# Will this change to a Trainium2 kernel pass its check?

The kernel runs 3 model parts in a row (olmo, olmoed, whisper) on the 8 cores of one Trainium2 chip. It is written with Tile and Bass and kept as a source tree under src/, which a build step joins into one file. The check builds it, runs it in the instruction-level simulator with the race detector on, and compares the outputs with a reference. The source before the change passes.

## The change

~~~diff
--- a/src/common/plan.py
+++ b/src/common/plan.py
@@ -24,7 +24,7 @@
 y_rows 256 olmo.join olmoed.join 2
 own_cols 512 olmo.mlp olmoed.sums
 th 2048 olmo.mlp olmoed.experts
-hid_rows 1024 olmo.mlp olmoed.experts 2
+hid_rows 1024 olmo.mlp olmoed.experts 3
 box0 4096 all.first all.last
 box1 4096 all.first all.last
 box2 4096 all.first all.last
--- a/src/olmo/plan.py
+++ b/src/olmo/plan.py
@@ -10,7 +10,7 @@
 g_m2 512 all.first join
 g_m2_rows 512 join olmoed.experts
 xT0 4096 qkv join
-xT1 4096 qkv join1
+xT1 4096 qkv mlp
 rope_same 4096 qkv qkv1
 rope_other 4096 qkv qkv1
 qk_stat0 32 qkv qkv
@@ -42,18 +42,18 @@
 y_sq0 512 proj join
 y_own0 512 proj join
 y_sum0 32 proj join
-y_sq1 512 proj1 join1
-y_own1 512 proj1 join1
-y_sum1 32 proj1 join1
-scaled 1024 join join1
-x1T0 1024 join proj1 4
-x1T1 1024 join1 olmoed.proj 4
-hid0 2048 mlp join1
-hid1 2048 join1 olmoed.proj
-part0 1024 proj1 finish 4
+y_sq1 512 proj1 mlp
+y_own1 512 proj1 mlp
+y_sum1 32 proj1 mlp
+scaled 1024 join mlp
+x1T0 1024 join mlp 4
+x1T1 1024 mlp olmoed.proj 4
+hid0 2048 mlp finish
+hid1 2048 mlp olmoed.proj
+part0 1024 mlp finish 4
 part1 1024 finish olmoed.experts 4
-x1_own0 512 proj1 finish
-x1_own1 512 join1 olmoed.experts
+x1_own0 512 mlp finish
+x1_own1 512 mlp olmoed.experts
 z_part 32 finish olmoed.finish 2
 z_base 32 finish olmoed.finish 2
 z_root 32 finish olmoed.finish 2
--- a/src/schedule.py
+++ b/src/schedule.py
@@ -77,17 +77,17 @@
         k.stream.forget("olmo_o")
         k.stream.run(1)
     with k.stage("olmo", "mlp"):
-        rows = [m0.first_block(i) for i in range(2)]
-        own = [own_rows(k, "x1_own0", m0.x1T)]
+        rows = [m0.first_block(0)]
+        m1 = mlp.Mlp(k, c1, join.join(k, c1, xT[1]))
+        k.filler.add("mlp1 block", m1.block(0))
+        k.filler.finish("mlp1 block")
+        rows.append(m0.first_block(1))
+        own = [own_rows(k, f"x1_own{m.ch.tb}", m.x1T) for m in (m0, m1)]
         for i in range(2):
             m0.flip(i, rows[i])
         with k.stage("olmoed", "enter"):
             small["olmoed"]["g_a_rows"] = k.sb("g_a_rows", [P, 256], BF)
             spread_rows(k, small["olmoed"]["g_a_rows"][:], small["olmoed"]["g_a"][:])
-        m1 = mlp.Mlp(k, c1, join.join(k, c1, xT[1]))
-        k.filler.add("mlp1 block", m1.block(0))
-        k.filler.finish("mlp1 block")
-        own.append(own_rows(k, "x1_own1", m1.x1T))
         k.stream.run(3)
         m0.first_down()
         k.filler.add("mlp1", m1.rest())
--- a/src/stages.py
+++ b/src/stages.py
@@ -1,6 +1,6 @@
 STAGES = [
     "all.first",
-    *(f"olmo.{s}" for s in ("enter", "qkv", "qkv1", "attend", "attend1", "proj", "join", "mlp", "proj1", "join1", "finish")),
+    *(f"olmo.{s}" for s in ("enter", "qkv", "qkv1", "attend", "attend1", "proj", "join", "proj1", "mlp", "finish")),
     *(f"olmoed.{s}" for s in ("enter", "qkv", "attend", "proj", "join", "experts", "sums", "finish")),
     *(f"whisper.{s}" for s in ("enter", "selfattn", "selfout", "cross", "crossout", "mlp", "down")),
     "all.last",
~~~

## Review

The change reorders the mlp stage in src/schedule.py, drops the join1 stage, and enlarges the copies of hid_rows. The first question is what the stages around src/schedule.py line 77 do in order before the change.

~~~text
$ cat -n src/schedule.py | sed -n '1,80p'
1	from contextlib import ExitStack
2	import concourse.bass as bass
3	from concourse import mybir
4	from src.common import attention, plan as plan_all, qkv
5	from src.common.kernel import Kernel
6	from src.common.owners import own_rows, spread_rows
7	from src.common.proj import project_out
8	from src.common.rope import make_tables
9	from src.common.slots import cut
10	from src.common.types import BF, Chain, P
11	from src.olmo import enter, finish, join, mlp, plan as olmo_plan
12	from src.olmo.config import CFG as OLMO
13	from src.olmoed import enter as e_enter, experts, finish as e_finish, join as e_join, plan as olmoed_plan
14	from src.olmoed.config import CFG as OLMOED
15	from src.whisper import enter as w_enter, heads, mlp as w_mlp, plan as whisper_plan, residual
16	from src.whisper.config import CFG as WHISPER
17	from src.whisper.crossattn import cross_attention
18	from src.whisper.memory import Memory
19	from src.whisper.selfattn import self_attention
20	from src.whisper.vectors import Vectors
21	PLANS = {"all": plan_all.BUFFERS, "olmo": olmo_plan.BUFFERS, "olmoed": olmoed_plan.BUFFERS, "whisper": whisper_plan.BUFFERS}
22	ORDERED = {mybir.EngineType.PE, mybir.EngineType.Activation, mybir.EngineType.DVE, mybir.EngineType.Pool, mybir.EngineType.SP}
23	ROWS = "R (j i) c -> S (R i) (j c)"
24	def small_loads(k, small, vec):
25	    olmoed_plan.load_vectors(k, OLMOED, small["olmoed"])
26	    vec.load()
27	def olmo(k, small, vec):
28	    c0, c1 = Chain(OLMO, 0), Chain(OLMO, 1)
29	    k.stream.run(7)
30	    small_loads(k, small, vec)
31	    k.sp_pid()
32	    w = {n: cut(k.stream.get(f"olmo_{n}"), 16, 256) for n in "qkv"}
33	    with k.stage("olmo", "qkv"):
34	        k.warm(3000)
35	        xT = [enter.flip_prompt(k, small["olmo"]["x"][0], 0)]
36	        tables = make_tables(k, OLMO, small["olmo"]["gain"], small["olmo"]["turn"])
37	        h0 = lambda kt: xT[0][:, kt]
38	        h1 = lambda kt: xT[1][:, kt]
39	        stat = [k.sb(f"qk_stat{tb}", [P, 2]) for tb in range(2)]
40	        rows = k.sb("k_rows", [P, 2 * P])
41	        k.warm(2000)
42	        tq = qkv.turned(k, c0, 0, qkv.project(k, h0, w["q"]), stat[0], tables)
43	        k.warm(1500)
44	        tk = qkv.turned(k, c0, 1, qkv.project(k, h0, w["k"]), stat[0], tables)
45	        qkv.send_stat(k, c0, stat[0])
46	        xT.append(enter.flip_prompt(k, small["olmo"]["x"][1], 1))
47	        q1 = qkv.project(k, h1, w["q"])
48	        qT, kT = zip(attention.flip_both(k, c0, tq, tk))
49	        k1 = qkv.project(k, h1, w["k"])
50	    with k.stage("olmo", "qkv1"):
51	        tq, tk = qkv.turned(k, c1, 0, q1, stat[1], tables), qkv.turned(k, c1, 1, k1, stat[1], tables)
52	        qkv.send_stat(k, c1, stat[1])
53	        v = [qkv.values(k, c0, h0, w["v"])]
54	        k.warm(1500)
55	    with k.stage("olmo", "attend"):
56	        attention.mix(k, c0, attention.exponentials(k, c0, qT[0], kT, rows), v)
57	        w["o"] = cut(k.stream.get("olmo_o"), 16, 256)
58	    with k.stage("olmo", "attend1"):
59	        q1T, k1T = attention.flip_both(k, c1, tq, tk)
60	        v.append(qkv.values(k, c1, h1, w["v"]))
61	        exps = attention.exponentials(k, c1, q1T, [kT[0], k1T], rows)
62	        k.stream.forget("olmo_q", "olmo_k", "olmo_v")
63	    with k.stage("olmo", "proj"):
64	        k.warm(1000)
65	        join.send_output(k, c0, project_out(k, c0, w["o"]), small["olmo"]["g_a2"])
66	        k.stream.run(1, after=k.exchange.arrival["mixes0"])
67	    with k.stage("olmo", "attend1"):
68	        attention.mix(k, c1, exps, v)
69	    with k.stage("olmo", "join"):
70	        k.warm(1500)
71	        gain = k.sb("g_m2_rows", [P, 256], BF)
72	        spread_rows(k, gain[:], small["olmo"]["g_m2"][:])
73	        m0 = mlp.Mlp(k, c0, join.join(k, c0, xT[0]))
74	        k.stream.run(13, after=k.exchange.arrival["y_sums0"])
75	    with k.stage("olmo", "proj1"):
76	        join.send_output(k, c1, project_out(k, c1, w["o"]), small["olmo"]["g_a2"])
77	        k.stream.forget("olmo_o")
78	        k.stream.run(1)
79	    with k.stage("olmo", "mlp"):
80	        rows = [m0.first_block(i) for i in range(2)]
~~~

The change reorders the mlp stage in src/schedule.py after line 77. The question for these lines is what follows the mlp stage, and which stages open after it.

~~~text
$ cat -n src/schedule.py | sed -n '80,150p'
80	        rows = [m0.first_block(i) for i in range(2)]
81	        own = [own_rows(k, "x1_own0", m0.x1T)]
82	        for i in range(2):
83	            m0.flip(i, rows[i])
84	        with k.stage("olmoed", "enter"):
85	            small["olmoed"]["g_a_rows"] = k.sb("g_a_rows", [P, 256], BF)
86	            spread_rows(k, small["olmoed"]["g_a_rows"][:], small["olmoed"]["g_a"][:])
87	        m1 = mlp.Mlp(k, c1, join.join(k, c1, xT[1]))
88	        k.filler.add("mlp1 block", m1.block(0))
89	        k.filler.finish("mlp1 block")
90	        own.append(own_rows(k, "x1_own1", m1.x1T))
91	        k.stream.run(3)
92	        m0.first_down()
93	        k.filler.add("mlp1", m1.rest())
94	    with k.stage("olmo", "finish"):
95	        k.fill(4000)
96	        x2 = finish.finish(k, c0, own[0], gain)
97	        k.stream.run(1, after=k.exchange.arrival["parts0"])
98	        return x2, m1, lambda: second_block(k, c1, own[1], gain)
99	def second_block(k, ch, own, gain):
100	    with k.stage("olmo", "finish1"):
101	        x2 = finish.finish(k, ch, own, gain)
102	        k.exchange.gather("y0_rows1", x2[:], ROWS, j=8, i=16)
103	def olmoed(k, small, vec, memory, x2, m1, second):
104	    c = Chain(OLMOED, 0)
105	    with k.stage("olmoed", "enter"):
106	        e_enter.send_input(k, OLMOED, x2, small["g_a_rows"])
107	        tables = make_tables(k, OLMOED, small["gain"], small["turn"])
108	        k.fill(6500)
109	        hT = e_enter.receive_input(k)
110	        h = lambda kt: hT[:, kt]
111	        k.stream.run(2, after=k.exchange.arrival["hT"])
112	    w = {n: cut(k.stream.get(f"olmoed_{n}"), 16, 256) for n in "qkvo"}
113	    with k.stage("olmoed", "qkv"):
114	        stat, rows = k.sb("qk_stat", [P, 2]), k.sb("k_rows", [P, P])
115	        tq = qkv.turned(k, c, 0, qkv.project(k, h, w["q"]), stat, tables)
116	        tk = qkv.turned(k, c, 1, qkv.project(k, h, w["k"]), stat, tables)
117	        qkv.send_stat(k, c, stat)
118	        e_enter.send_raw(k, x2)
119	        v = qkv.values(k, c, h, w["v"])
120	        qT, kT = attention.flip_both(k, c, tq, tk)
121	        k.fill(3000)
122	    with k.stage("olmoed", "attend"):
123	        attention.mix(k, c, attention.exponentials(k, c, qT, [kT], rows), [v])
124	        k.stream.forget("olmoed_q", "olmoed_k", "olmoed_v")
125	        k.stream.run(1, after=k.exchange.arrival["qk_stats"])
126	        k.fill(4500)
127	    with k.stage("olmoed", "proj"):
128	        e_join.send_residual(k, c, project_out(k, c, w["o"]))
129	        k.stream.forget("olmoed_o")
130	        k.stream.run(1, after=k.exchange.arrival["mixes"])
131	        k.fill(5000)
132	        k.filler.finish("mlp1")
133	    with k.stage("olmoed", "join"):
134	        x1T, h2T = e_join.join(k, c, small["g_m"])
135	        k.stream.run(7, after=k.exchange.arrival["y_sums"])
136	    with k.stage("olmoed", "experts"):
137	        m1.send_all()
138	        with k.stage("whisper", "enter"):
139	            vec.prepare()
140	        k.exchange.gather("y0_rows0", x2[:], ROWS, j=8, i=16)
141	        hid = experts.experts(k, OLMOED, h2T, small["gates_bf"], {2: second})
142	    with k.stage("olmoed", "sums"):
143	        k.stream.run(4)
144	        experts.sums(k, OLMOED, hid)
145	        memory.add_chunks(k, WHISPER, vec, range(4))
146	        x1_own = own_rows(k, "x1_own", x1T)
147	    with k.stage("olmoed", "finish"):
148	        k.fill(7000)
149	        x3 = e_finish.finish(k, x1_own)
150	        k.stream.run(2, after=k.exchange.arrival["parts"])
~~~

The change touches plans under src/ and the stage list. The question is which files make up src/, so that the placement code and the mlp code can be opened next.

~~~text
$ wc -l src/*
    1 src/NAME
  206 src/build.py
   49 src/common/arena.py
   54 src/common/attention.py
   25 src/common/banks.py
   24 src/common/boxes.py
   31 src/common/consts.py
   20 src/common/exchange.py
   20 src/common/filler.py
   31 src/common/gated.py
   49 src/common/kernel.py
   20 src/common/norms.py
    4 src/common/order.py
   32 src/common/owners.py
    5 src/common/pe.py
   62 src/common/pipeline.py
   41 src/common/plan.py
   15 src/common/proj.py
   33 src/common/qkv.py
   27 src/common/rope.py
   18 src/common/slots.py
   41 src/common/stream.py
   14 src/common/types.py
    6 src/main.py
    4 src/olmo/config.py
   12 src/olmo/enter.py
   12 src/olmo/finish.py
   25 src/olmo/join.py
   43 src/olmo/mlp.py
   82 src/olmo/plan.py
    5 src/olmoed/config.py
   21 src/olmoed/enter.py
   23 src/olmoed/experts.py
    7 src/olmoed/finish.py
   22 src/olmoed/join.py
   65 src/olmoed/plan.py
  216 src/schedule.py
   23 src/shards.py
    7 src/stages.py
   12 src/whisper/config.py
   55 src/whisper/crossattn.py
   29 src/whisper/enter.py
   29 src/whisper/heads.py
   50 src/whisper/memory.py
   37 src/whisper/mlp.py
   87 src/whisper/plan.py
   35 src/whisper/residual.py
   37 src/whisper/selfattn.py
   42 src/whisper/vectors.py
 1808 total
~~~

The file list shows src/olmo/mlp.py with 43 lines, and lines 79-93 of src/schedule.py show the mlp stage, where m0.first_block(1) would now follow the mlp1 block. What do first_block, flip, block, first_down and rest of src/olmo/mlp.py allocate and issue?

~~~text
$ cat -n src/olmo/mlp.py | sed -n '1,43p'
1	from src.common.gated import flip_hidden, gated, partial_sums, send_piece
2	from src.common.slots import cut
3	from src.common.types import BF, P
4	class Mlp:
5	    def __init__(self, k, ch, x1T):
6	        self.k, self.ch, self.x1T = k, ch, x1T
7	        with k.stage("olmo", "mlp"):
8	            self.hid = k.sb(f"hid{ch.tb}", [P, 8, P], BF)
9	    def slots(self, which, i):
10	        return [self.k.stream.get(f"olmo_{which}{i}{h}") for h in range(2)]
11	    def new_parts(self):
12	        with self.k.stage("olmo", "down"):
13	            return [self.k.sb(f"part{self.ch.tb}", [P, 512], BF) for _ in range(4)]
14	    def flip(self, i, rows):
15	        flip_hidden(self.k, self.hid[:, 4 * i : 4 * i + 4], rows)
16	    def send(self, n, part):
17	        send_piece(self.k, f"parts{self.ch.tb}", part, n)
18	    def first_block(self, i):
19	        return self.k.pipeline.gated(self.x1T, self.slots("gate", i), self.slots("up", i), 0.5)
20	    def first_down(self):
21	        self.k.pipeline.partial_sums(self.new_parts(), self.hid, [self.k.stream.get(f"olmo_down{u}") for u in range(4)], self.send)
22	    def block(self, i):
23	        k = self.k
24	        def weight(which):
25	            w = [cut(s, 8, 512) for s in self.slots(which, i)]
26	            return lambda kt: w[kt // 8][:, kt % 8]
27	        rows = yield from gated(k, lambda kt: self.x1T[kt // 4][:, kt % 4], weight("gate"), weight("up"), 0.5)
28	        k.stream.forget(*(f"olmo_{w}{i}{h}" for w in ("gate", "up") for h in range(2)))
29	        yield 300
30	        self.flip(i, rows)
31	        yield 300
32	    def down(self):
33	        k = self.k
34	        self.parts = self.new_parts()
35	        w = [cut(k.stream.get(f"olmo_down{u}"), 2, 2048) for u in range(4)]
36	        yield from partial_sums(k, self.parts, self.hid, lambda kt: w[kt // 2][:, kt % 2], 8)
37	        k.stream.forget(*(f"olmo_down{u}" for u in range(4)))
38	    def rest(self):
39	        for part in (self.block(1), self.down()):
40	            yield from part
41	    def send_all(self):
42	        for n, part in enumerate(self.parts):
43	            self.send(n, part)
~~~

Lines 7-43 of src/olmo/mlp.py show that hid is allocated in the constructor, that first_block runs through k.pipeline.gated without a flip, and that block flips inside and forgets its weights. What does src/common/pipeline.py issue on which engines, and what does it wait for?

~~~text
$ cat -n src/common/pipeline.py | sed -n '1,62p'
1	from src.common.types import ACT, ALU, BF, P
2	def whole(tiles):
3	    return [t.tensor.ap() for t in tiles]
4	class Pipeline:
5	    def __init__(self, k):
6	        self.k, self.turn = k, 0
7	        names = ("gate0", "gate1", "up0", "up1", "act", "mid", "out")
8	        self.sets = [{n: k.tc.alloc_semaphore(f"pipe_{n}_{i}") for n in names} for i in range(2)]
9	        self.sums = {n: k.tc.alloc_semaphore(f"sums_{n}") for n in ("mm0", "mm1", "last", "out0", "out1", "out2", "out3")}
10	    def products(self, out, hT, slot, half):
11	        w = slot[:].rearrange("p (k c) -> p k c", k=8)
12	        for i in range(8):
13	            kt = 8 * half + i
14	            mm = self.k.nc.tensor.matmul(out[:], hT[kt // 4][:, kt % 4], w[:, i], start=kt == 0, stop=kt == 15)
15	        return mm
16	    def gated(self, hT, gate, up, half, column=None):
17	        k, nc = self.k, self.k.nc
18	        s = self.sets[self.turn % 2]
19	        self.turn += 1
20	        acc = [k.ps("mm", [P, 512]) for _ in range(2)]
21	        for name, slot, out, h in (("gate0", gate[0], acc[0], 0), ("gate1", gate[1], acc[0], 1), ("up0", up[0], acc[1], 0)):
22	            with k.tc.tile_critical(name=name, done={(s[name], 1): whole([slot, out, *hT[2 * h : 2 * h + 2]])}):
23	                self.products(out, hT, slot, h).then_inc(s[name], 1)
24	        th, hid = k.sb("th", [P, 512]), k.sb("hid_rows", [P, 512], BF)
25	        used, factor = [*acc, th, hid], half
26	        if column is not None:
27	            used, factor = [*used, half], half[:, column : column + 1]
28	        done = {(s["up1"], 1): whole([up[1], *hT[2:4]]), (s["act"], 1): [], (s["mid"], 1): [], (s["out"], 1): whole(used)}
29	        with k.tc.tile_critical(name="gated", done=done):
30	            self.products(acc[1], hT, up[1], 1).then_inc(s["up1"], 1)
31	            nc.scalar.activation(th[:], acc[0][:], ACT.Tanh, scale=0.5).then_inc(s["act"], 1)
32	            nc.vector.wait_ge(s["act"], 1)
33	            nc.vector.scalar_tensor_tensor(th[:], th[:], 1.0, acc[0][:], ALU.add, ALU.mult).then_inc(s["mid"], 1)
34	            nc.vector.wait_ge(s["mid"], 1)
35	            nc.vector.wait_ge(s["up1"], 1)
36	            nc.vector.scalar_tensor_tensor(hid[:], th[:], factor, acc[1][:], ALU.mult, ALU.mult).then_inc(s["out"], 1)
37	        return hid
38	    def partial_sums(self, parts, hid, slots, send):
39	        k, nc, s = self.k, self.k.nc, self.sums
40	        ys = [k.ps("mm", [P, 512]) for _ in parts]
41	        def grow(u):
42	            w = slots[u][:].rearrange("p (k c) -> p k c", k=2)
43	            kts = 2 * len(slots)
44	            for kt in (2 * u, 2 * u + 1):
45	                for n, y in enumerate(ys):
46	                    mm = nc.tensor.matmul(y[:], hid[:, kt], w[:, kt % 2, 512 * n : 512 * n + 512], start=kt == 0, stop=kt == kts - 1)
47	                    if kt == kts - 1:
48	                        mm.then_inc(s["last"], 1)
49	            return mm
50	        for u, slot in enumerate(slots[:-1]):
51	            turn = s[f"mm{u % 2}"]
52	            with k.tc.tile_critical(name="grow", done={(turn, 1): whole([slot, hid, *ys])}):
53	                grow(u).then_inc(turn, 1)
54	        done = {(s[f"out{n}"], 1): whole((ys[n], parts[n])) for n in range(4)}
55	        with k.tc.tile_critical(name="sums", done={(s["last"], 4): whole((hid, slots[-1])), **done}):
56	            grow(len(slots) - 1)
57	            for n, (y, part) in enumerate(zip(ys, parts)):
58	                engine, copy = (nc.vector, nc.vector.tensor_copy) if n % 2 else (nc.scalar, nc.scalar.copy)
59	                engine.wait_ge(s["last"], n + 1)
60	                copy(part[:], y[:]).then_inc(s[f"out{n}"], 1)
61	        for n, part in enumerate(parts):
62	            send(n, part)
~~~

The constructor of Mlp allocates hid, and src/olmo/mlp.py imports flip_hidden and gated from src/common/gated.py. Where does that file allocate hid_rows, and what does flip_hidden read?

~~~text
$ cat -n src/common/gated.py | sed -n '1,31p'
1	from src.common.types import ACT, ALU, BF, P
2	WIDE = 263
3	def product(k, out, pairs):
4	    pairs = list(pairs)
5	    for i, (lhs, rhs) in enumerate(pairs):
6	        k.nc.tensor.matmul(out, lhs, rhs, start=i == 0, stop=i == len(pairs) - 1)
7	        yield WIDE
8	def gated(k, hT, gate, up, half):
9	    nc = k.nc
10	    acc = []
11	    for w in (gate, up):
12	        acc.append(k.ps("mm", [P, 512]))
13	        yield from product(k, acc[-1][:], ((hT(kt), w(kt)) for kt in range(16)))
14	    th, hid = k.sb("th", [P, 512]), k.sb("hid_rows", [P, 512], BF)
15	    nc.scalar.activation(th[:], acc[0][:], ACT.Tanh, scale=0.5)
16	    nc.vector.scalar_tensor_tensor(th[:], th[:], 1.0, acc[0][:], ALU.add, ALU.mult)
17	    nc.vector.scalar_tensor_tensor(hid[:], th[:], half, acc[1][:], ALU.mult, ALU.mult)
18	    return hid
19	def flip_hidden(k, out, hid):
20	    tr = k.ps("tr", [P, 8, P], BF)
21	    for i in range(4):
22	        k.nc.tensor.transpose(tr[:, i], hid[:, i * P : (i + 1) * P], k.consts.ident_bf[:])
23	    k.nc.scalar.copy(out, tr[:, 0:4])
24	def partial_sums(k, parts, hid, w, kts):
25	    nc = k.nc
26	    for n, part in enumerate(parts):
27	        y = k.ps("mm", [P, 512])
28	        yield from product(k, y[:], ((hid[:, kt], w(kt)[:, 512 * n : 512 * n + 512]) for kt in range(kts)))
29	        (nc.vector.tensor_copy if n % 2 else nc.scalar.copy)(part[:], y[:])
30	def send_piece(k, name, part, n):
31	    k.exchange.scatter(name, part[:], "R (S i) c -> S (R i) c", at=k.exchange.inbox[name][:, 512 * n : 512 * n + 512])
~~~

src/common/gated.py and src/common/pipeline.py both allocate th and hid_rows and take mm banks; pipeline.py also uses pipe semaphores. Hazards to settle: bytes that the new plan lets tiles share, hid_rows and PSUM slots, reused pipe semaphores, and a queue that blocks. How does src/common/arena.py place the plan's tiles?

~~~text
$ cat -n src/common/arena.py | sed -n '1,49p'
1	from src.common.types import BF
2	from src.stages import STAGES
3	GRAIN = 32
4	def up(n):
5	    return (n + GRAIN - 1) // GRAIN * GRAIN
6	class Buffer:
7	    def __init__(self, layer, tag, size, first, last, copies):
8	        self.key, self.size, self.copies = (layer, tag), up(size), copies
9	        self.first, self.last, self.at = STAGES.index(first), STAGES.index(last), None
10	        assert self.first <= self.last, self.key
11	    def meets(self, other):
12	        return self.first <= other.last and other.first <= self.last
13	def read_plan(layer, text):
14	    for line in text.strip().split("\n"):
15	        tag, size, first, last, *more = line.split()
16	        first, last = (s if "." in s else f"{layer}.{s}" for s in (first, last))
17	        yield Buffer(layer, tag, int(size), first, last, int(more[0]) if more else 1)
18	def place(buffers):
19	    placed = []
20	    for b in sorted(buffers, key=lambda b: (-b.size * b.copies, b.first)):
21	        b.at = 0
22	        for other in sorted((o for o in placed if b.meets(o)), key=lambda o: o.at):
23	            if b.at + b.size * b.copies <= other.at:
24	                break
25	            b.at = max(b.at, other.at + other.size * other.copies)
26	        placed.append(b)
27	    return max(b.at + b.size * b.copies for b in placed)
28	class Arena:
29	    def __init__(self, tc, stack, plans):
30	        buffers = [b for layer, text in plans.items() for b in read_plan(layer, text)]
31	        self.size = place(buffers)
32	        self.plan = {b.key: b for b in buffers}
33	        assert len(self.plan) == len(buffers), "a tag is planned twice"
34	        self.pool = stack.enter_context(tc.sbuf_pool(name="arena", bufs=1))
35	        self.count = 0
36	    def tile(self, layer, tag, shape, dtype):
37	        b = self.plan.get((layer, tag)) or self.plan[("all", tag)]
38	        size = 2 if dtype == BF else 4
39	        for n in shape[1:]:
40	            size *= n
41	        assert size <= b.size, f"{b.key}: {size} > {b.size}"
42	        self.count += 1
43	        pad = [128, b.size // (2 if dtype == BF else 4)]
44	        whole = self.pool.tile(pad, dtype, tag=f"{b.key[0]}_{tag}", offset=b.at, bufs=b.copies, name=f"{b.key[0]}_{tag}_{self.count}")
45	        flat = whole[0 : shape[0], 0 : size // (2 if dtype == BF else 4)]
46	        if len(shape) == 2:
47	            return flat
48	        names = "abcdef"[: len(shape) - 1]
49	        return flat.rearrange(f"p ({' '.join(names)}) -> p {' '.join(names)}", **{n: s for n, s in zip(names[:-1], shape[1:-1])})
~~~

The change edits lifetimes in src/olmo/plan.py around lines 10-60. Which tiles stand in that plan in full, and which of them begin or end at the stages that the change moves?

~~~text
$ cat -n src/olmo/plan.py | sed -n '1,80p'
1	from src.common.rope import load_tables
2	from src.common.slots import by_head, columns, shard, tall
3	from src.common.types import P
4	BUFFERS = """
5	x_nat0 4096 all.first qkv
6	x_nat1 4096 all.first qkv
7	rope_gain 1024 all.first qkv
8	rope_turn 512 all.first qkv
9	g_a2 32 all.first proj1
10	g_m2 512 all.first join
11	g_m2_rows 512 join olmoed.experts
12	xT0 4096 qkv join
13	xT1 4096 qkv join1
14	rope_same 4096 qkv qkv1
15	rope_other 4096 qkv qkv1
16	qk_stat0 32 qkv qkv
17	qk_stat1 32 qkv qkv1
18	k_rows 1024 qkv attend1
19	turned00 512 qkv qkv
20	turned10 512 qkv qkv
21	turned01 512 qkv1 attend1
22	turned11 512 qkv1 attend1
23	v0 512 qkv1 join
24	v1 512 attend join
25	qT0 512 qkv attend
26	kT0 512 qkv attend1
27	qT1 512 attend attend1
28	kT1 512 attend attend1
29	sm_s 1024 attend join 2
30	sm_e 512 attend join 2
31	sm_p 512 attend join 2
32	sm_top 32 attend join 2
33	sm_bias 32 attend join 2
34	sm_total 32 attend join 2
35	sm_inv 32 attend join 2
36	qk_scale0 32 attend attend
37	qk_scale1 32 attend1 attend1
38	pT0 512 attend attend
39	pT1 1024 attend1 join
40	mix0 512 attend proj
41	mix1 512 attend1 proj1
42	y_sq0 512 proj join
43	y_own0 512 proj join
44	y_sum0 32 proj join
45	y_sq1 512 proj1 join1
46	y_own1 512 proj1 join1
47	y_sum1 32 proj1 join1
48	scaled 1024 join join1
49	x1T0 1024 join proj1 4
50	x1T1 1024 join1 olmoed.proj 4
51	hid0 2048 mlp join1
52	hid1 2048 join1 olmoed.proj
53	part0 1024 proj1 finish 4
54	part1 1024 finish olmoed.experts 4
55	x1_own0 512 proj1 finish
56	x1_own1 512 join1 olmoed.experts
57	z_part 32 finish olmoed.finish 2
58	z_base 32 finish olmoed.finish 2
59	z_root 32 finish olmoed.finish 2
60	z_scaled 1024 finish olmoed.finish
61	x2_own0 512 finish olmoed.experts
62	x2_own1 512 olmoed.experts whisper.enter
63	"""
64	def plan(k, cfg, small):
65	    nc, ins, add = k.nc, k.ins, k.stream.add
66	    def prompt(tb, queue):
67	        queue.dma_start(out=small["x"][tb][:], in_=ins["olmo_x"][tb * P : (tb + 1) * P, :])
68	    prompt(0, nc.scalar)
69	    load_tables(k, cfg, small["gain"], small["turn"], nc.scalar)
70	    nc.scalar.dma_start(out=small["g_a2"][:], in_=ins["olmo_g_a2"][:].rearrange("(p b) -> p b", b=2))
71	    nc.scalar.dma_start(out=small["g_m2"][:], in_=ins["olmo_g_m2"][:].rearrange("(j c) -> j c", j=8))
72	    add("olmo_q", shard(ins["olmo_w_q"][:, :]))
73	    add("olmo_k", shard(ins["olmo_w_k"][:, :]))
74	    k.stream.small(lambda: prompt(1, nc.sync))
75	    add("olmo_v", shard(ins["olmo_w_v"][:, :]))
76	    add("olmo_o", by_head(ins["olmo_w_o"][:, :]))
77	    for i in range(2):
78	        for w in ("gate", "up"):
79	            for h in range(2):
80	                add(f"olmo_{w}{i}{h}", columns(ins[f"olmo_w_{w}"][:, 512 * i : 512 * i + 512], 4 * h, 4))
~~~

The function place in src/common/arena.py packs tiles by stage range, and the olmo plan has x1T0, x1T1, hid0, hid1 and part0 in neighbouring stages. How does src/common/stream.py take the rest of SBUF, and how do get, forget and run order its weight loads?

~~~text
$ cat -n src/common/stream.py | sed -n '1,41p'
1	from src.common.order import wait_for
2	from src.common.types import BF, P
3	SLOTS = 18
4	SLOT = 4096
5	RUN = 4096
6	class Stream:
7	    def __init__(self, k, stack):
8	        self.k = k
9	        self.pool = stack.enter_context(k.tc.sbuf_pool(name="ring", bufs=SLOTS))
10	        self.landed = [k.tc.alloc_semaphore(f"landed{i}") for i in range(SLOTS)]
11	        self.items, self.slots, self.next, self.turn, self.gate = [], {}, 0, 0, None
12	    def add(self, name, parts):
13	        self.items.append((name, parts))
14	    def small(self, load):
15	        self.items.append((None, load))
16	    def run(self, slots, after=None):
17	        self.gate = after or self.gate
18	        while self.next < len(self.items) and (slots or self.items[self.next][0] is None):
19	            name, what = self.items[self.next]
20	            self.next += 1
21	            if name is None:
22	                what()
23	            else:
24	                self._load(name, what)
25	                slots -= 1
26	    def _load(self, name, parts):
27	        parts = parts() if callable(parts) else parts
28	        slot, sem = self.pool.tile([P, SLOT], BF, tag="slot", name=f"w_{name}"), self.landed[self.turn % SLOTS]
29	        self.turn += 1
30	        with self.k.tc.tile_critical(name=f"load_{name}", done={(sem, 16 * len(parts)): [slot]}) as section:
31	            for view, src in parts:
32	                self.k.nc.sync.dma_start(out=view(slot), in_=src, max_dma_last_dim=RUN).then_inc(sem, 16)
33	        if self.gate is not None:
34	            wait_for(self.k.tc, section, self.gate, "keeps the DMA engines free for an exchange")
35	            self.gate = None
36	        self.slots[name] = slot
37	    def get(self, name):
38	        return self.slots[name]
39	    def forget(self, *names):
40	        for name in names:
41	            del self.slots[name]
~~~

The ring in src/common/stream.py is 18 slots of 4096 BF elements. How many mm and tr banks does src/common/banks.py give, for a gated product held over a join?

~~~text
$ cat -n src/common/banks.py | sed -n '1,25p'
1	from src.common.types import F32
2	PLAN = {
3	    "mm": (0, 1, 4),
4	    "spare": (4, 1, 1),
5	    "tr": (5, 1, 2),
6	    "small": (7, 1, 1),
7	}
8	BANK = 2048
9	class Banks:
10	    def __init__(self, tc, stack):
11	        self.pool = stack.enter_context(tc.psum_pool(name="banks", bufs=1))
12	        self.count = 0
13	    def tile(self, tag, shape, dtype):
14	        first, banks, copies = PLAN[tag]
15	        self.count += 1
16	        n = banks * BANK // (4 if dtype == F32 else 2)
17	        whole = self.pool.tile([128, n], dtype, tag=tag, offset=first * BANK, bufs=copies, name=f"{tag}_{self.count}")
18	        size = 1
19	        for x in shape[1:]:
20	            size *= x
21	        flat = whole[0 : shape[0], 0:size]
22	        if len(shape) == 2:
23	            return flat
24	        names = "abcd"[: len(shape) - 1]
25	        return flat.rearrange(f"p ({' '.join(names)}) -> p {' '.join(names)}", **dict(zip(names[:-1], shape[1:-1])))
~~~

The new ranges let hid0 (mlp to finish) share bytes with mix1 (attend1 to proj1), although src/olmo/mlp.py line 8 allocates hid0 in join. Which lines of src/common allocate or read a mix tile, and do they follow that allocation?

~~~text
$ grep -rnE 'mix|sbuf_pool|usable|alloc_sbuf|tile_pool' src/common
src/common/proj.py:4:    mixes = k.exchange.receive(f"mixes{ch.sfx}").rearrange("p r (h t) -> p r h t", h=2)
src/common/proj.py:8:        accumulate(k.nc, y[:, b], ((cols[:, h, b], mixes[:, h // 2, h % 2]) for h in range(16)))
src/common/arena.py:34:        self.pool = stack.enter_context(tc.sbuf_pool(name="arena", bufs=1))
src/common/stream.py:9:        self.pool = stack.enter_context(k.tc.sbuf_pool(name="ring", bufs=SLOTS))
src/common/attention.py:47:def mix(k, ch, exps, v):
src/common/attention.py:49:    acc, out = k.ps("mm", [P, 512]), k.sb(f"mix{ch.sfx}", [P, 2, P], BF)
src/common/attention.py:54:    k.exchange.gather(f"mixes{ch.sfx}", flat, "R p c -> S p R c")
src/common/boxes.py:3:    "mixes0": (0, 256), "parts0": (0, 256), "x2T": (0, 32), "wh_mixes1": (0, 192), "wh_out": (0, 160),
src/common/boxes.py:4:    "mixes1": (1, 256), "parts1": (1, 256), "wh_rows1": (1, 160), "wh_hids2": (1, 96),
src/common/boxes.py:5:    "ys0": (2, 256), "mixes": (2, 256), "wh_in": (2, 160), "wh_mixes2": (2, 192), "wh_hids1": (2, 192),
~~~

src/common/attention.py lines 49-54 gather mix1 when it is made, before hid0 is allocated. The hazards named are settled below, except the exact arena peak and its usable end, which were not printed as one figure. Does the changed kernel pass its build, race check and comparison?

## Verdict

1. The change runs join(c1) and m1.block(0) between the two m0.first_block parts, swaps proj1 ahead of mlp in the stage list, and gives hid_rows three copies.
2. hid_rows: rows[0], the m1 rows and rows[1] are now live or rotating together. Two copies would make rows[1] wait on rows[0]'s later flip; three (common/plan.py) close it.
3. mm has four copies (banks.py line 3). gated takes two and its out count frees both; block(0) takes two, and first_block(1) two more after it.
4. Pipe semaphores: the turn order is unchanged (pipeline.py lines 18-19).
5. Ring: run(3) still follows both gate0/up0 readers, so no load of run(3) waits on a later reader.
6. Bytes: x1T0, xT1 and x1T1 all meet in mlp and are kept apart. hid0 is allocated in join, before proj1; mix1 was gathered earlier (attention.py line 54). By the placement order hid0 likely falls inside rope_other's bytes, which g_a2 must avoid.
7. Size weighs most: mlp likely becomes the fullest stage, beside the 18 ring slots of 8192 bytes. The usable end stays open, weighed as small.

Forecast: passes.

## The check

~~~text
tile_stack_olmo_olmoed_whisper.py: 47 modules, 1650 lines
Relative error of output 0 in the simulator: 5.200e-03
Relative error of output 1 in the simulator: 6.083e-03
Relative error of output 2 in the simulator: 7.068e-03
1 passed
~~~

## What the pass rests on

The changed kernel passed. The third hid_rows copy stands out, since lines of the diff hold rows[0] across two later hid_rows tiles. Where do the docs say what happens when a tile is read after its slot is asked for again?

~~~text
$ grep -rnE '[Dd]eadlock|tile slot|last use|bufs=.{0,80}(wait|hang|too few)|released' docs/trainium-docs/programming-models/02-tile.md
(library or docs, not printed)
~~~

Where in lib/concourse/tile_rust.pyi is the scheduler's handling of tile slots and releases described?

~~~text
$ grep -rnE '[Dd]eadlock|tile slot|release_inst|out of order|trace order|traced order|program order|in order' lib/concourse/tile_rust.pyi
(library or docs, not printed)
~~~

02-tile.md line 206 says that under a manual schedule an instruction needing a slot that only a later one on its engine frees stops the compile; tile_rust.pyi lines showed no rule on slots. Where does src/ use ORDERED or a manual schedule, and on which engines?

~~~text
$ grep -rnE 'ORDERED|manual_schedule' src
src/schedule.py:22:ORDERED = {mybir.EngineType.PE, mybir.EngineType.Activation, mybir.EngineType.DVE, mybir.EngineType.Pool, mybir.EngineType.SP}
src/schedule.py:210:        with tc.manual_schedule(engines=ORDERED):
~~~

src/schedule.py lines 22 and 210 fix the written order for PE, Activation, DVE, Pool and SP. The vector write of the second m0 block's hid_rows therefore stands ahead of the own_rows copies, and m0's flips follow those. With one copy fewer, does the build find that cycle?

The third copy of hid_rows in src/common/plan.py lets rows[0] stay unread while m1.block(0) and m0.first_block(1) take hid_rows tiles. With two copies, first_block(1) needs the slot of rows[0], which m0.flip(0) frees. Under manual_schedule the vector write of that tile precedes the own_rows copies, and PE transposes those before the flip. The copies then wait behind the write, and the flip behind the copies, so the build should stop with a deadlock over a tile slot.

~~~diff
--- a/src/common/plan.py
+++ b/src/common/plan.py
@@ -24,7 +24,7 @@
 y_rows 256 olmo.join olmoed.join 2
 own_cols 512 olmo.mlp olmoed.sums
 th 2048 olmo.mlp olmoed.experts
-hid_rows 1024 olmo.mlp olmoed.experts 3
+hid_rows 1024 olmo.mlp olmoed.experts 2
 box0 4096 all.first all.last
 box1 4096 all.first all.last
 box2 4096 all.first all.last
~~~

Likely a deadlock at the build: Tile's scheduler should report a wait for a hid_rows tile slot, with the second m0 gated section held and m0.flip(0) behind it; the simulator should never start.

~~~text
tile_stack_olmo_olmoed_whisper.py: 47 modules, 1650 lines
Relative error of output 0 in the simulator: 5.200e-03
Relative error of output 1 in the simulator: 6.083e-03
Relative error of output 2 in the simulator: 7.068e-03
1 passed
~~~

The run passed with two hid_rows copies, so no slot cycle was found; the block's freed copy likely served first_block(1). The lifetime of x1T0 through mlp, which keeps x1T1 off its bytes while first_block(1) and own_rows still read it, remains to be tested. Does ending it at proj1 make the build stop?

The plan keeps x1T0 until mlp, so x1T1, which begins in mlp, gets other bytes. If x1T0 ends at proj1, place in src/common/arena.py should put both at offset 0: the placed tiles that meet x1T1 start at xT1 or the boxes. The vector writes of join(c1) then need bytes that own_rows reads later on the same engine, under the manual schedule, so Tile's build should report a deadlock.

~~~diff
--- a/src/olmo/plan.py
+++ b/src/olmo/plan.py
@@ -46,7 +46,7 @@
 y_own1 512 proj1 mlp
 y_sum1 32 proj1 mlp
 scaled 1024 join mlp
-x1T0 1024 join mlp 4
+x1T0 1024 join proj1 4
 x1T1 1024 mlp olmoed.proj 4
 hid0 2048 mlp finish
 hid1 2048 mlp olmoed.proj
~~~

Likely a deadlock at the build: an x1T1 tile should wait for the release of an x1T0 tile, which first_block(1) and own_rows use later in the written order; the simulator should never start.

~~~text
tile_stack_olmo_olmoed_whisper.py: 47 modules, 1650 lines
E   concourse.bass_interp.DeadlockException: Deadlock detected!
E   Tile w_olmoed_up00_1106 (needed by I-3513, InstRemoteWaitInc from src/common/stream.py:30) is waiting for a slot of tag 'slot' of pool 'ring' (bufs=18); all of that tag's slots are held by w_olmo_down0_772, w_olmo_down1_778, w_olmo_down2_784, w_olmo_down3_790, w_olmo_gate00_211, w_olmo_gate01_217, w_olmo_gate10_748, w_olmo_gate11_754, w_olmo_up00_223, w_olmo_up01_675, w_olmo_up10_760, w_olmo_up11_766, w_olmoed_gate00_816, w_olmoed_gate01_871, w_olmoed_k_801, w_olmoed_o_811, w_olmoed_q_796, w_olmoed_v_806.
E   Tile olmo_x1T1_143_950 (needed by I-952, InstTensorTensor from src/olmo/join.py:24) is waiting for a slot of tag 'olmo_x1T1' of pool 'arena' (bufs=4); live tiles on the bytes of that tag's free slots: olmo_x1T0_125_731, olmo_x1T0_127_735, olmo_x1T0_129_739, olmo_x1T0_131_743.
E   If the tiles on a line above must be live at the same time, raise bufs= for their tag or give some of them another tag.
E   If tiles on the same bytes must be live at the same time, give one of them other bytes, for example with offset= or a larger ring window.
Core 0 deadlocked waiting for tile slot w_olmoed_up00_1106 (space=SB, bytes=1048576, tag=Some("slot_ring_101")) in I-3513
Core 0 deadlocked waiting for tile slot olmo_x1T1_143_950 (space=SB, bytes=131072, tag=Some("olmo_x1T1_arena_95")) in I-952
(cores stuck: [0]; every core's waits and its program are in check.log)
1 failed
~~~

## Why

The change writes join(c1) in src/schedule.py before m0.first_block(1) and the own_rows call on m0.x1T, which still use x1T0. In src/olmo/plan.py, x1T0 now lasts through mlp, where x1T1 begins, so place in src/common/arena.py keeps their bytes apart. With x1T0 ended at proj1, the build stopped: x1T1, needed at src/olmo/join.py line 24, waited for a slot on bytes of four live x1T0 tiles. The runs do not isolate the other hazards.

The verdict and the first try slipped in holding that first_block(1) needs a third hid_rows copy: two passed, and m1.block(0), written before it, flips its own tile (src/olmo/mlp.py line 30).

To carry away: x1T0 and x1T1 held where x1T0's reads were written before join(c1) or their planned stages met, and failed where reads followed join(c1) and those stages did not meet.

Read before the verdict: src/schedule.py:1-80, src/schedule.py:80-150, src/olmo/mlp.py:1-43, src/common/pipeline.py:1-62, src/common/gated.py:1-31, src/common/arena.py:1-49, src/olmo/plan.py:1-80, src/common/stream.py:1-41, src/common/banks.py:1-25.
